# Will this change to a Trainium2 kernel pass its check?

The kernel runs 3 model parts in a row (gte, moonl, ernie) on the 8 cores of one Trainium2 chip. It is written with Tile and Bass and kept as a source tree under src/, which a build step joins into one file. The check builds it, runs it in the instruction-level simulator with the race detector on, and compares the outputs with a reference. The source before the change passes.

## The change

~~~diff
--- a/src/ernie/plan.py
+++ b/src/ernie/plan.py
@@ -3,7 +3,7 @@
 from src.ernie.config import ALL, COLS, HEADS, KEYS, KV, PAIRS, PAST, SEQS, TILES, WIDTH
 def bufs(buf):
     return [
-        buf("ernie_keys", (P, PAIRS, PAST, P), BF16, G_FFN, M_OUT),
+        buf("ernie_keys", (P, PAIRS, PAST, P), BF16, LOAD, M_OUT),
         buf("ernie_vals", (P, PAIRS, PAST, P), BF16, G_FFN, E_ATT),
         buf("ernie_keys_t", (P, PAIRS, PAST, P), BF16, M_OUT, E_ATT),
         buf("ernie_w_q", (P, TILES, 2048), BF16, M_ATT, E_QKV),
--- a/src/gte/attention.py
+++ b/src/gte/attention.py
@@ -2,7 +2,8 @@
 from src.common.exchange import exchange, scatter
 from src.common.kit import Alu, P
 from src.common.softmax import add_rows, diagonal, exponentials, inverse_sums, mix_values, negative_max
-from src.gte.config import ALL, HEADS, KEY_TILES, QUERIES, SCALE, TOKENS, place
+from src.gte.config import KEY_TILES, QUERIES, SCALE, place
+from src.gte.qkv import values
 UNITS = [[(h, q, 128, 0)] for h in range(2) for q in (0, 128)] + [[(0, 256, 64, 0), (1, 256, 64, 64)]]
 UNITS += [[(2, 0, 128, 0)], [(2, 128, 128, 0)], [(2, 256, 64, 0)]]
 def maxima(kit, u):
@@ -24,16 +25,16 @@
                 add_rows(kit, ps[:, first : first + n], diag[:, u, at : at + n], P)
     exponentials(kit, kit.sb("gte_p")[:, head, tile, :], ps[:], SCALE)
 def accumulate(kit, heads, acc, tile):
-    values, p = kit.sb("gte_v"), kit.sb("gte_p")
+    v, p = kit.sb("gte_v"), kit.sb("gte_p")
     for i, head in enumerate(heads):
-        mix_values(kit, acc, i, values[:, tile, head * 64 : head * 64 + 64], p[:, head, tile, :], tile == 0, tile == KEY_TILES - 1, one_bank=False)
+        mix_values(kit, acc, i, v[:, tile, head * 64 : head * 64 + 64], p[:, head, tile, :], tile == 0, tile == KEY_TILES - 1, one_bank=False)
 def finish(kit, acc, out, inverse, rows):
     half = kit.sb("gte_half")
     inverse_sums(kit, inverse, acc[:rows, 1])
     for h in range(2):
         slots = out[:, 4 * h : 4 * h + 4, :].rearrange("p s i -> p (s i)")
         kit.nc.vector.scalar_tensor_tensor(out=slots, in0=acc[:rows, 0], scalar=half[:rows, h : h + 1], in1=inverse, op0=Alu.mult, op1=Alu.mult)
-ORDER = "M4 M0 M1 W00 M2 W01 W02 M3 W03 W04 M5 W10 W11 M6 A0 W12 A1 M7 W13 A2 W14 A3 W20 A4 W21 W22 B0 W23 B1 W24 B2 B3 B4"
+ORDER = "M4 M0 V0 M1 V1 W00 M2 V2 W01 V3 W02 M3 V4 W03 W04 M5 W10 W11 M6 A0 W12 A1 M7 W13 A2 W14 A3 W20 A4 W21 W22 B0 W23 B1 W24 B2 B3 B4"
 def attention(kit):
     acc = rest = None
     with kit.tc.manual_schedule(engines={EngineType.PE}):
@@ -43,6 +44,8 @@
                 maxima(kit, *at)
             elif kind == "W":
                 weights(kit, *at)
+            elif kind == "V":
+                values(kit, *at)
             elif kind == "A":
                 acc = acc or kit.ps(6, [P, 2, 512], banks=2)
                 accumulate(kit, (0, 1), acc[:, :, :QUERIES], *at)
--- a/src/gte/load.py
+++ b/src/gte/load.py
@@ -2,11 +2,11 @@
 import numpy as np
 from src.common.kit import BF16, P, spread
 from src.common.transpose import rows_to_columns
-from src.gte.config import COLS, KEY_TILES, TILES, TOKENS
+from src.gte.config import COLS, KEY_TILES, QUERIES, TILES, TOKENS
 def tokens(kit):
-    rows, tok = kit.sb("gte_rows"), kit.sb("gte_cs_tok")
-    tiles = [(rows, rows[:, tile, :], kit.ins["gte_x"][tile * P : (tile + 1) * P, :]) for tile in range(KEY_TILES)]
-    return tiles, [(tok, tok[:, c], kit.ins[n][:, :].rearrange("(i s) w -> i s w", s=8)) for c, n in enumerate(("gte_cos", "gte_sin"))]
+    tiles, tok = [kit.sb(f"gte_rows{tile}") for tile in range(KEY_TILES)], kit.sb("gte_cs_tok")
+    loads = [(rows, rows[:], kit.ins["gte_x"][tile * P : (tile + 1) * P, :]) for tile, rows in enumerate(tiles)]
+    return loads, [(tok, tok[:, c], kit.ins[n][:, :].rearrange("(i s) w -> i s w", s=8)) for c, n in enumerate(("gte_cos", "gte_sin"))]
 def biases(kit):
     rows, v, loads = kit.sb("gte_bias_rows"), kit.sb("gte_bias_v"), []
     for i, name in enumerate(("gte_b_q", "gte_b_k")):
@@ -37,20 +37,21 @@
         ps = kit.ps(6 + c, [P, 8, TOKENS], BF16)
         for s in range(8):
             nc.tensor.transpose(ps[:, s, :], rep[:, c, s, :], kit.mats["ident"][:TOKENS, :TOKENS])
-        copy(out[:, c, :].rearrange("p (i s) -> p i s", s=8), ps[:].rearrange("p s i -> p i s"))
-    own = out[:].rearrange("p c (i s) -> p c s i", s=8)[:, :, bass.ds(kit.half_act * 4, 4), :]
-    nc.scalar.copy(kit.sb("gte_cs_own")[:].rearrange("p c (s i) -> p c s i", s=4), own)
+        copy(out[:, c, :], ps[:].rearrange("p s i -> p (s i)"))
+    nc.scalar.copy(kit.sb("gte_cs_own")[:], out[:, :, bass.ds(kit.half_act * QUERIES, QUERIES)])
 def bias_columns(kit):
     ps = kit.ps(7, [P, 4], BF16)
     kit.nc.tensor.transpose(ps[:], kit.sb("gte_bias_rows")[:], kit.mats["ident"][:4, :4])
     kit.nc.vector.tensor_copy(kit.sb("gte_bias")[:], ps[:])
 def columns(kit, tile):
-    nc, rows = kit.nc, kit.sb("gte_rows")
+    nc, rows = kit.nc, kit.sb(f"gte_rows{tile}")
     ps = kit.ps(tile % 2, [P, TILES, P], BF16)
     for k in range(TILES):
-        nc.tensor.transpose(ps[:, k, :], rows[:, tile, :].rearrange("t (p k) -> t k p", k=TILES)[:, k, :], kit.mats["ident"])
+        nc.tensor.transpose(ps[:, k, :], rows[:].rearrange("t (p k) -> t k p", k=TILES)[:, k, :], kit.mats["ident"])
     copy = nc.scalar.copy if tile % 2 else nc.vector.tensor_copy
-    copy(kit.sb("gte_cols")[:, :, tile * P : (tile + 1) * P], ps[:])
+    out = kit.sb("gte_cols")[:].rearrange("p k (s i) -> p k s i", s=8)
+    for k in range(0, TILES, 3):
+        copy(out[:, k : k + 3, :, 16 * tile : 16 * tile + 16], ps[:, k : k + 3, :].rearrange("p k (i s) -> p k s i", s=8))
 def own_columns(kit):
     rows_to_columns(kit, kit.sb("gte_x")[:], kit.sb("gte_x_tok")[:], 1)
 
--- a/src/gte/plan.py
+++ b/src/gte/plan.py
@@ -2,7 +2,7 @@
 from src.common.stages import G_ATT, G_END, G_FFN, G_OUT, G_QKV, LOAD, M_ATT, M_OUT
 from src.gte.config import ALL, COLS, GROUPS, HEADS, KEY_TILES, QUERIES, SPAN, SPANS, TILES, TOKENS, WIDTH
 def bufs(buf):
-    weights = [buf(f"gte_w_{w}", (P, TILES, COLS), BF16, LOAD, G_QKV) for w in ("k", "q", "v")]
+    weights = [buf(f"gte_w_{w}", (P, TILES, COLS), BF16, LOAD, G_ATT) for w in ("k", "q", "v")]
     weights += [buf("gte_w_o", (P, GROUPS, WIDTH), BF16, LOAD, G_OUT), buf("gte_w_o_rest", (64, GROUPS, WIDTH), BF16, LOAD, G_OUT)]
     weights += [buf(f"gte_w_{w}", (P, TILES, 384), BF16, LOAD, G_FFN) for w in ("gate", "up")]
     weights += [buf("gte_w_down", (P, 3, WIDTH), BF16, LOAD, G_FFN)]
@@ -16,8 +16,8 @@
             buf(f"gte_recv{s}", (P, 8, TILES * SPAN), BF16, G_FFN, G_END),
         ]
     return weights + spans + [
-        buf("gte_rows", (P, KEY_TILES, WIDTH), BF16, LOAD, G_QKV),
-        buf("gte_cols", (P, TILES, ALL), BF16, LOAD, G_QKV),
+        *(buf(f"gte_rows{tile}", (P, WIDTH), BF16, LOAD, G_QKV) for tile in range(KEY_TILES)),
+        buf("gte_cols", (P, TILES, ALL), BF16, LOAD, G_ATT),
         buf("gte_x_tok", (TOKENS, WIDTH), BF16, LOAD, G_ATT),
         buf("gte_x", (P, TILES, TOKENS), BF16, G_ATT, G_OUT),
         buf("gte_cs_tok", (TOKENS, 2, 8, 32), BF16, LOAD, G_QKV),
@@ -26,7 +26,7 @@
         buf("gte_cs_own", (P, 2, QUERIES), BF16, LOAD, G_QKV),
         buf("gte_bias_rows", (4, P), BF16, LOAD, G_QKV),
         buf("gte_bias", (P, 4), F32, LOAD, G_QKV),
-        buf("gte_bias_v", (1, COLS), BF16, LOAD, G_QKV),
+        buf("gte_bias_v", (1, COLS), BF16, LOAD, G_ATT),
         buf("gte_half", (P, 2), F32, LOAD, G_ATT),
         buf("gte_raw0", (P, 1, QUERIES), BF16, G_QKV, G_QKV),
         buf("gte_raw1", (P, 1, QUERIES), BF16, G_QKV, G_QKV),
--- a/src/gte/qkv.py
+++ b/src/gte/qkv.py
@@ -7,11 +7,8 @@
     nc, cols, w, n = kit.nc, kit.sb("gte_cols"), kit.sb(f"gte_w_{which}"), kit.turn("piece")
     ps = kit.ps(2 + n % 2, [P, 1, QUERIES])
     for k in range(TILES):
-        x, out = cols[:, k, half * QUERIES : (half + 1) * QUERIES], ps[:, 0, :]
-        if which == "q":
-            x = cols[:, k, :].rearrange("p (i s) -> p s i", s=8)[:, bass.ds(kit.half_pe * 4, 4), :]
-            out = out.rearrange("p (s i) -> p s i", s=4)
-        nc.tensor.matmul(out, lhsT=w[:, k, 64 * tile : 64 * tile + P], rhs=x, start=k == 0, stop=k == TILES - 1)
+        own = bass.ds(kit.half_pe * QUERIES, QUERIES) if which == "q" else slice(half * QUERIES, (half + 1) * QUERIES)
+        nc.tensor.matmul(ps[:, 0, :], lhsT=w[:, k, 64 * tile : 64 * tile + P], rhs=cols[:, k, own], start=k == 0, stop=k == TILES - 1)
     raw, column = kit.sb(f"gte_raw{n % 2}"), 2 * (which == "k") + tile
     nc.scalar.activation(raw[:], ps[:], Act.Identity, bias=kit.sb("gte_bias")[:, column : column + 1])
     if which == "k":
@@ -21,9 +18,9 @@
         writes = [(place(h)[1], kit.sb("gte_q")[place(h)[1], h : h + 1, :]) for h in range(HEADS) if place(h)[0] == tile]
         angles = kit.sb("gte_cs_own")
     turn(kit, raw[:], kit.mats["gte_swap"], angles, 4 + n % 2, (f"turn_one{n % 2}", f"turn_two{n % 2}"), writes)
-def _values(kit, tile):
+def values(kit, tile):
     nc, cols, w = kit.nc, kit.sb("gte_cols"), kit.sb("gte_w_v")
-    ps = kit.ps(6 + tile % 2, [P, COLS])
+    ps = kit.ps(tile % 2 + 6, [P, COLS])
     for k in range(TILES):
         nc.tensor.matmul(ps[:], lhsT=cols[:, k, tile * P : (tile + 1) * P], rhs=w[:, k, :], start=k == 0, stop=False)
     nc.tensor.matmul(ps[:], lhsT=kit.ones[0:1, :], rhs=kit.sb("gte_bias_v")[:], start=False, stop=True)
@@ -38,6 +35,4 @@
             _piece(kit, "k", tile, half)
     for tile in range(2):
         _piece(kit, "q", tile, 0)
-    for tile in range(KEY_TILES):
-        _values(kit, tile)
 
--- a/src/schedule.py
+++ b/src/schedule.py
@@ -43,10 +43,14 @@
     tiles, angles = gte_load.tokens(kit)
     stage.stream(None, consts(kit), tiles[:2], gte_load.projection(kit, "k"), tiles[2:], angles, gte_load.biases(kit),
                  gte_load.projection(kit, "q"), gte_load.projection(kit, "v"))
+    kit.me_sync = tc.nc.sync.partition_id()
     stage.fence()
     kit.tables.switch(EXP_LN)
-    stage("gte prepare", set_consts, warm_up(8), gte_load.clear, gte_load.load_own, vec.load, moonl_load.load, ernie_load.load)
-    stage.stream(None, gte_load.output_weight(kit), *weights("gte", "gate", "up", "down"), *weights("moonl", "kv", "lift", "q", "o", "gate", "up", "down"))
+    stage("gte prepare", set_consts, warm_up(8))
+    stage.fence()
+    stage("gte small", gte_load.clear, gte_load.load_own, vec.load, moonl_load.load, ernie_load.load)
+    stage.stream(None, gte_load.output_weight(kit), *weights("gte", "gate", "up", "down"), *weights("moonl", "kv", "lift", "q", "o", "gate", "up", "down"),
+                 "ernie_keys")
     stage("gte qkv", gte_qkv.qkv)
     stage("gte attention", gte_attention.attention)
     stage.fence()
@@ -54,10 +58,9 @@
     stage("gte output", gte_output.output, warm_up(14))
     stage.fence()
     stage("gte ffn", gte_ffn.ffn)
-    kit.me_sync = tc.nc.sync.partition_id()
-    stage.stream("gte_ffn", "ernie_keys", *weights("ernie", "k", "v"), "ernie_vals")
+    stage.stream("gte_ffn", *weights("ernie", "k", "v"), "ernie_vals")
     stage("gte finish", gte_finish.finish)
-    stage("moonl latents", moonl_qkv.normed, moonl_qkv.latents)
+    stage("moonl latents", moonl_qkv.normed, moonl_qkv.latents, warm_up(12))
     stage("moonl lift", moonl_attention.lift)
     stage("moonl queries", moonl_qkv.queries)
     stage.fence()
~~~

## Review

The diff widens lifetimes in src/gte/plan.py (gte_cols, gte_w_k, gte_w_q, gte_w_v, gte_bias_v to G_ATT) and splits gte_rows into per-tile tiles. In src/gte/plan.py, which tiles and stage ranges stand beside the changed ones?

~~~text
$ cat -n src/gte/plan.py | sed -n '1,60p'
1	from src.common.kit import BF16, F32, P
2	from src.common.stages import G_ATT, G_END, G_FFN, G_OUT, G_QKV, LOAD, M_ATT, M_OUT
3	from src.gte.config import ALL, COLS, GROUPS, HEADS, KEY_TILES, QUERIES, SPAN, SPANS, TILES, TOKENS, WIDTH
4	def bufs(buf):
5	    weights = [buf(f"gte_w_{w}", (P, TILES, COLS), BF16, LOAD, G_QKV) for w in ("k", "q", "v")]
6	    weights += [buf("gte_w_o", (P, GROUPS, WIDTH), BF16, LOAD, G_OUT), buf("gte_w_o_rest", (64, GROUPS, WIDTH), BF16, LOAD, G_OUT)]
7	    weights += [buf(f"gte_w_{w}", (P, TILES, 384), BF16, LOAD, G_FFN) for w in ("gate", "up")]
8	    weights += [buf("gte_w_down", (P, 3, WIDTH), BF16, LOAD, G_FFN)]
9	    spans = []
10	    for s in range(len(SPANS)):
11	        spans += [
12	            buf(f"gte_x1_half{s}", (P, TILES * SPAN), BF16, G_OUT, G_FFN),
13	            buf(f"gte_x1_all{s}", (P, 8, TILES * SPAN), BF16, G_ATT, G_FFN),
14	            buf(f"gte_hid{s}", (P, 3, 8 * SPAN), BF16, G_FFN, G_FFN),
15	            buf(f"gte_part{s}", (P, 8, TILES * SPAN), BF16, G_FFN, G_END),
16	            buf(f"gte_recv{s}", (P, 8, TILES * SPAN), BF16, G_FFN, G_END),
17	        ]
18	    return weights + spans + [
19	        buf("gte_rows", (P, KEY_TILES, WIDTH), BF16, LOAD, G_QKV),
20	        buf("gte_cols", (P, TILES, ALL), BF16, LOAD, G_QKV),
21	        buf("gte_x_tok", (TOKENS, WIDTH), BF16, LOAD, G_ATT),
22	        buf("gte_x", (P, TILES, TOKENS), BF16, G_ATT, G_OUT),
23	        buf("gte_cs_tok", (TOKENS, 2, 8, 32), BF16, LOAD, G_QKV),
24	        buf("gte_cs_rep", (TOKENS, 2, 8, P), BF16, LOAD, G_QKV),
25	        buf("gte_cs", (P, 2, ALL), BF16, LOAD, G_QKV),
26	        buf("gte_cs_own", (P, 2, QUERIES), BF16, LOAD, G_QKV),
27	        buf("gte_bias_rows", (4, P), BF16, LOAD, G_QKV),
28	        buf("gte_bias", (P, 4), F32, LOAD, G_QKV),
29	        buf("gte_bias_v", (1, COLS), BF16, LOAD, G_QKV),
30	        buf("gte_half", (P, 2), F32, LOAD, G_ATT),
31	        buf("gte_raw0", (P, 1, QUERIES), BF16, G_QKV, G_QKV),
32	        buf("gte_raw1", (P, 1, QUERIES), BF16, G_QKV, G_QKV),
33	        buf("gte_k", (P, 2, ALL), BF16, G_QKV, G_ATT),
34	        buf("gte_v", (P, KEY_TILES, COLS), BF16, G_QKV, G_ATT),
35	        buf("gte_q", (P, HEADS, QUERIES), BF16, LOAD, G_ATT),
36	        buf("gte_max", (P, 8), F32, LOAD, G_ATT),
37	        buf("gte_diag", (P, 8, P), BF16, G_ATT, G_ATT),
38	        buf("gte_p", (P, HEADS, KEY_TILES, QUERIES), BF16, G_ATT, G_ATT),
39	        buf("gte_inv0", (P, QUERIES), F32, G_ATT, G_ATT),
40	        buf("gte_inv1", (64, QUERIES), F32, G_ATT, G_ATT),
41	        buf("gte_mix", (P, 8, TOKENS), BF16, G_ATT, G_OUT),
42	        buf("gte_mix_rest", (64, 8, TOKENS), BF16, G_ATT, G_OUT),
43	        buf("gte_mix_recv", (P, 8, TOKENS), BF16, LOAD, G_OUT),
44	        buf("gte_mix_rest_recv", (64, 8, TOKENS), BF16, LOAD, G_OUT),
45	        buf("gte_mixed", (P, GROUPS, TOKENS), BF16, G_OUT, G_OUT),
46	        buf("gte_mixed_rest", (64, GROUPS, TOKENS), BF16, G_OUT, G_OUT),
47	        buf("gte_sum1", (P, TILES, TOKENS), F32, G_OUT, G_OUT),
48	        buf("gte_x1", (P, TILES, TOKENS), F32, G_OUT, G_END),
49	        buf("gte_sum2", (P, TILES, TOKENS), F32, G_FFN, G_END),
50	        buf("gte_y", (P, TILES, TOKENS), BF16, G_END, M_OUT),
51	        buf("gte_y_tok", (TOKENS, WIDTH), BF16, M_ATT, M_OUT),
52	        buf("gte_y_all", (TOKENS, 8, WIDTH), BF16, M_ATT, M_OUT),
53	    ]
~~~

src/gte/plan.py lines 5 to 44 showed many LOAD and G_ATT tiles beside the ones that now live to G_ATT, but not where any is placed. buf takes a first and a last stage. Which code places these tiles, and where are the stage numbers, fixed sizes and the arena set?

~~~text
$ grep -rnE 'def buf|arena|Arena|G_QKV|^(PAIRS|PAST|KEYS|TILES|WIDTH|ALL|COLS|KEY_TILES|QUERIES|TOKENS|GROUPS|HEADS|SPANS?|KV|SEQS).* =|def stream|def fence|kit\.sb = |def sb|def ps' src
src/gte/config.py:3:TOKENS = 80
src/gte/config.py:4:SPANS = ((0, 40), (40, 80))
src/gte/config.py:5:SPAN = 40
src/gte/config.py:6:ALL = 640
src/gte/config.py:7:QUERIES = 320
src/gte/config.py:8:WIDTH = 768
src/gte/config.py:9:TILES = 6
src/gte/config.py:10:HEADS = 3
src/gte/config.py:11:GROUPS = 4
src/gte/config.py:12:COLS = 192
src/gte/config.py:13:KEY_TILES = 5
src/gte/plan.py:2:from src.common.stages import G_ATT, G_END, G_FFN, G_OUT, G_QKV, LOAD, M_ATT, M_OUT
src/gte/plan.py:4:def bufs(buf):
src/gte/plan.py:5:    weights = [buf(f"gte_w_{w}", (P, TILES, COLS), BF16, LOAD, G_QKV) for w in ("k", "q", "v")]
src/gte/plan.py:19:        buf("gte_rows", (P, KEY_TILES, WIDTH), BF16, LOAD, G_QKV),
src/gte/plan.py:20:        buf("gte_cols", (P, TILES, ALL), BF16, LOAD, G_QKV),
src/gte/plan.py:23:        buf("gte_cs_tok", (TOKENS, 2, 8, 32), BF16, LOAD, G_QKV),
src/gte/plan.py:24:        buf("gte_cs_rep", (TOKENS, 2, 8, P), BF16, LOAD, G_QKV),
src/gte/plan.py:25:        buf("gte_cs", (P, 2, ALL), BF16, LOAD, G_QKV),
src/gte/plan.py:26:        buf("gte_cs_own", (P, 2, QUERIES), BF16, LOAD, G_QKV),
src/gte/plan.py:27:        buf("gte_bias_rows", (4, P), BF16, LOAD, G_QKV),
src/gte/plan.py:28:        buf("gte_bias", (P, 4), F32, LOAD, G_QKV),
src/gte/plan.py:29:        buf("gte_bias_v", (1, COLS), BF16, LOAD, G_QKV),
src/gte/plan.py:31:        buf("gte_raw0", (P, 1, QUERIES), BF16, G_QKV, G_QKV),
src/gte/plan.py:32:        buf("gte_raw1", (P, 1, QUERIES), BF16, G_QKV, G_QKV),
src/gte/plan.py:33:        buf("gte_k", (P, 2, ALL), BF16, G_QKV, G_ATT),
src/gte/plan.py:34:        buf("gte_v", (P, KEY_TILES, COLS), BF16, G_QKV, G_ATT),
src/ernie/config.py:3:SEQS = 3
src/ernie/config.py:4:ALL = 24
src/ernie/config.py:5:TILES = 8
src/ernie/config.py:6:HEADS = 16
src/ernie/config.py:7:KV = 2
src/ernie/config.py:9:PAST = 11
src/ernie/config.py:10:KEYS = PAST + 1
src/ernie/config.py:11:PAIRS = SEQS * KV
src/ernie/config.py:12:COLS = PAIRS * GROUP
src/ernie/config.py:16:WIDTH = 1024
src/ernie/plan.py:4:def bufs(buf):
src/moonl/config.py:3:TOKENS = 64
src/moonl/config.py:4:SPANS = ((0, 32), (32, 64))
(67 lines in all)
~~~

The printed part showed PAIRS = 6 from SEQS 3 and KV 2, PAST = 11 in src/ernie/config.py, but its 40 lines ended before the placing code. The diff calls kit.sb, kit.ps, stage.stream, stage.fence and partition_id. In which files of src/ are these defined?

~~~text
$ grep -rnE 'def (sb|ps|stream|fence|turn|place|pack|span|alloc\w*|plan|warm_up|exchange|values|weights|load)\(|class |partition_id|half_pe|half_act|me_sync' src
src/gte/config.py:16:def place(head):
src/gte/config.py:18:class FFN:
src/gte/attention.py:17:def weights(kit, head, tile):
src/gte/load.py:41:    own = out[:].rearrange("p c (i s) -> p c s i", s=8)[:, :, bass.ds(kit.half_act * 4, 4), :]
src/gte/qkv.py:12:            x = cols[:, k, :].rearrange("p (i s) -> p s i", s=8)[:, bass.ds(kit.half_pe * 4, 4), :]
src/ernie/config.py:17:class FFN:
src/ernie/load.py:7:    src = kit.ins[name][:, :, :, :].rearrange("(n r) k (p t) e -> r p n k (t e)", r=8, p=P)[kit.me_sync]
src/ernie/load.py:18:def load(kit):
src/ernie/qkv.py:24:def values(kit):
src/moonl/config.py:22:class FFN:
src/moonl/attention.py:35:def weights(kit, head, j):
src/moonl/load.py:12:def load(kit):
src/schedule.py:40:    kit.half_pe, kit.half_act = tc.nc.tensor.partition_id() // 4, tc.nc.scalar.partition_id() // 4
src/schedule.py:41:    kit.me = tc.nc.gpsimd.partition_id()
src/schedule.py:57:    kit.me_sync = tc.nc.sync.partition_id()
src/schedule.py:83:def weights(layer, *names):
src/schedule.py:85:def warm_up(count):
src/schedule.py:89:class Stages:
src/schedule.py:96:    def fence(self):
src/schedule.py:98:    def stream(self, gate, *loads, queue=None):
src/common/kit.py:10:class Kit:
src/common/kit.py:15:    def turn(self, name):
src/common/kit.py:18:    def sb(self, name):
src/common/kit.py:20:    def ps(self, bank, shape, dtype=F32, banks=1):
src/common/arena.py:7:class Buf(NamedTuple):
src/common/arena.py:17:def place(bufs, limit=SBUF_BYTES):
src/common/arena.py:31:class Arena:
src/common/arena.py:39:    def sb(self, name):
src/common/arena.py:44:    def ps(self, bank, shape, dtype, banks=1):
src/common/stream.py:4:class Stream:
src/common/tables.py:3:class Tables:
src/common/rope.py:15:def turn(kit, raw, swap, angles, bank, scratch, writes, rows=None):
src/common/vectors.py:2:class Vectors:
src/common/vectors.py:11:    def load(self, kit):
src/common/vectors.py:15:    def turn(self, kit, bank):
src/common/exchange.py:3:def exchange(kit, moves, lane="a"):
src/build.py:43:class Module:
src/build.py:112:            self.edit(n.lineno, line.index(n.name.encode(), line.index(b"class " if isinstance(n, ast.ClassDef) else b"def ", n.col_offset) + 4), n.name, self.prefix + n.name)
src/build.py:158:def load(name):
src/build.py:181:    def place(name):
~~~

The same diff names may sit in files of src/common. Which files does that folder hold?

~~~text
$ wc -l src/common/*
   48 src/common/arena.py
   37 src/common/consts.py
   15 src/common/exchange.py
   29 src/common/ffn.py
   24 src/common/kit.py
   33 src/common/norm.py
   11 src/common/order.py
   15 src/common/project.py
   25 src/common/rope.py
   16 src/common/scratch.py
   22 src/common/softmax.py
    1 src/common/stages.py
   31 src/common/stream.py
   18 src/common/tables.py
   13 src/common/transpose.py
   23 src/common/vectors.py
  361 total
~~~

Both results pointed to src/common/arena.py: Buf at line 7, place at 17, Arena at 31, with 48 lines in all. The tiles whose last stage moves to G_ATT, and ernie_keys from LOAD, pass through it. How does place pick offsets, and when does it refuse?

~~~text
$ cat -n src/common/arena.py | sed -n '1,48p'
1	import math
2	from typing import NamedTuple
3	from concourse import mybir
4	SBUF_BYTES = 206 * 1024
5	BANK_BYTES = 2048
6	ALIGN = 32
7	class Buf(NamedTuple):
8	    name: str
9	    shape: tuple
10	    dtype: object
11	    born: int
12	    last: int
13	    @property
14	    def bytes(self):
15	        size = math.prod(self.shape[1:]) * mybir.dt.size(self.dtype)
16	        return -(-size // ALIGN) * ALIGN
17	def place(bufs, limit=SBUF_BYTES):
18	    out, done = {}, []
19	    for b in sorted(bufs, key=lambda b: -b.bytes * (b.last - b.born + 1)):
20	        taken = sorted((out[o.name], out[o.name] + o.bytes) for o in done if o.born <= b.last and b.born <= o.last)
21	        at = 0
22	        for low, high in taken:
23	            if at + b.bytes <= low:
24	                break
25	            at = max(at, high)
26	        assert at + b.bytes <= limit, f"no room for {b.name}: {at} + {b.bytes} bytes"
27	        assert b.name not in out, b.name
28	        out[b.name] = at
29	        done.append(b)
30	    return out
31	class Arena:
32	    def __init__(self, tc, stack, bufs):
33	        self.bufs = {b.name: b for b in bufs}
34	        self.offsets = place(bufs)
35	        self.pool = stack.enter_context(tc.sbuf_pool(name="arena", bufs=1))
36	        self.banks = stack.enter_context(tc.psum_pool(name="banks", bufs=1))
37	        self.tiles = {}
38	        self.count = 0
39	    def sb(self, name):
40	        if name not in self.tiles:
41	            b = self.bufs[name]
42	            self.tiles[name] = self.pool.tile(list(b.shape), b.dtype, name=name, offset=self.offsets[name])
43	        return self.tiles[name]
44	    def ps(self, bank, shape, dtype, banks=1):
45	        self.count += 1
46	        size = math.prod(shape[1:]) * mybir.dt.size(dtype)
47	        assert size <= banks * BANK_BYTES and bank + banks <= 8, (bank, shape)
48	        return self.banks.tile(list(shape), dtype, name=f"ps{self.count}", offset=bank * BANK_BYTES)
~~~

The definitions grep pointed to src/schedule.py, which the diff reorders: partition_id at lines 40, 41 and 57, class Stages at 89, fence at 96 and stream at 98. What order do the stages, fences and gated streams give before the change, and what do a fence and a stream do?

~~~text
$ cat -n src/schedule.py | sed -n '32,111p'
32	           ("moonl_g_m", 1024), ("ernie_g_a", 1024), ("ernie_g_m", 1024))
33	def run(tc, ins, outs, stack):
34	    vec = Vectors(VECTORS)
35	    bufs = const_bufs(Buf, E_END) + scratch_bufs(Buf) + vec.bufs(Buf, E_END)
36	    bufs += gte_plan.bufs(Buf) + moonl_plan.bufs(Buf) + ernie_plan.bufs(Buf)
37	    kit = Kit(tc, ins, outs, Arena(tc, stack, bufs))
38	    kit.vec, kit.tables, kit.stream = vec, Tables(kit), Stream(kit)
39	    stage = Stages(kit)
40	    kit.half_pe, kit.half_act = tc.nc.tensor.partition_id() // 4, tc.nc.scalar.partition_id() // 4
41	    kit.me = tc.nc.gpsimd.partition_id()
42	    kit.half = kit.me // 4
43	    tiles, angles = gte_load.tokens(kit)
44	    stage.stream(None, consts(kit), tiles[:2], gte_load.projection(kit, "k"), tiles[2:], angles, gte_load.biases(kit),
45	                 gte_load.projection(kit, "q"), gte_load.projection(kit, "v"))
46	    stage.fence()
47	    kit.tables.switch(EXP_LN)
48	    stage("gte prepare", set_consts, warm_up(8), gte_load.clear, gte_load.load_own, vec.load, moonl_load.load, ernie_load.load)
49	    stage.stream(None, gte_load.output_weight(kit), *weights("gte", "gate", "up", "down"), *weights("moonl", "kv", "lift", "q", "o", "gate", "up", "down"))
50	    stage("gte qkv", gte_qkv.qkv)
51	    stage("gte attention", gte_attention.attention)
52	    stage.fence()
53	    stage("prepare", turn_vectors, gte_load.own_columns, moonl_load.prepare, ernie_load.prepare, warm_up(12))
54	    stage("gte output", gte_output.output, warm_up(14))
55	    stage.fence()
56	    stage("gte ffn", gte_ffn.ffn)
57	    kit.me_sync = tc.nc.sync.partition_id()
58	    stage.stream("gte_ffn", "ernie_keys", *weights("ernie", "k", "v"), "ernie_vals")
59	    stage("gte finish", gte_finish.finish)
60	    stage("moonl latents", moonl_qkv.normed, moonl_qkv.latents)
61	    stage("moonl lift", moonl_attention.lift)
62	    stage("moonl queries", moonl_qkv.queries)
63	    stage.fence()
64	    stage("moonl attention", moonl_attention.attention)
65	    stage.fence()
66	    stage("warm", warm_up(12))
67	    stage("gte send", gte_finish.send)
68	    early, late = ([load] for load in weight(kit, "ernie_w_q", 2))
69	    stage.stream("moonl_queries", early)
70	    stage("moonl output", moonl_output.output, warm_up(14))
71	    stage("ernie keys", ernie_cache.transposes)
72	    stage.fence()
73	    stage("moonl ffn", moonl_ffn.ffn)
74	    stage.stream("moonl_ffn", late, *weights("ernie", "o"))
75	    stage("moonl finish", moonl_finish.finish)
76	    stage("ernie qkv", ernie_qkv.normed, ernie_qkv.queries_and_keys, ernie_qkv.values)
77	    stage("moonl send", moonl_finish.send)
78	    stage.stream("moonl_finish1", *weights("ernie", "gate", "up", "down"))
79	    stage("ernie attention", ernie_attention.attention)
80	    stage("ernie output", ernie_output.output, warm_up(10))
81	    stage("ernie ffn", ernie_ffn.ffn, warm_up(12))
82	    stage("ernie finish", ernie_finish.finish)
83	def weights(layer, *names):
84	    return [f"{layer}_w_{n}" for n in names]
85	def warm_up(count):
86	    return lambda kit: warm(kit, count, 7)
87	def turn_vectors(kit):
88	    kit.vec.turn(kit, 3)
89	class Stages:
90	    def __init__(self, kit):
91	        self.kit = kit
92	    def __call__(self, name, *parts):
93	        with self.kit.nc.named_scope(name.replace(" ", "_")):
94	            for part in parts:
95	                part(self.kit)
96	    def fence(self):
97	        self.kit.tc.no_sync_barrier()
98	    def stream(self, gate, *loads, queue=None):
99	        flat = []
100	        for load in loads:
101	            flat += load_of(self.kit, load) if isinstance(load, str) else load
102	        with self.kit.nc.named_scope(f"stream_{gate}"):
103	            return self.kit.stream.window(f"stream_{gate}", flat, self.kit.marks.get(gate), queue)
104	def load_of(kit, name):
105	    if name in ("ernie_keys", "ernie_vals"):
106	        return ernie_load.cache(kit, name, name.replace("keys", "k_past").replace("vals", "v_past"))
107	    return weight(kit, name)
~~~

The diff moves values into the PE order string of src/gte/attention.py; values in src/gte/qkv.py uses bank tile % 2 + 6, beside acc on bank 6 with 2 banks. Which banks do maxima, weights, accumulate and finish take?

~~~text
$ cat -n src/gte/attention.py | sed -n '1,70p'
1	from concourse.mybir import EngineType
2	from src.common.exchange import exchange, scatter
3	from src.common.kit import Alu, P
4	from src.common.softmax import add_rows, diagonal, exponentials, inverse_sums, mix_values, negative_max
5	from src.gte.config import ALL, HEADS, KEY_TILES, QUERIES, SCALE, TOKENS, place
6	UNITS = [[(h, q, 128, 0)] for h in range(2) for q in (0, 128)] + [[(0, 256, 64, 0), (1, 256, 64, 64)]]
7	UNITS += [[(2, 0, 128, 0)], [(2, 128, 128, 0)], [(2, 256, 64, 0)]]
8	def maxima(kit, u):
9	    nc, q, keys, low = kit.nc, kit.sb("gte_q"), kit.sb("gte_k"), kit.sb("gte_max")
10	    ps = kit.ps(2 * (kit.turn("maxima") % 2), [P, 2, 512], banks=2)
11	    rows = sum(n for _, _, n, _ in UNITS[u])
12	    for head, first, n, at in UNITS[u]:
13	        for half in range(2):
14	            nc.tensor.matmul(ps[at : at + n, half, :QUERIES], lhsT=q[:, head, first : first + n], rhs=keys[:, place(head)[0], half * QUERIES : (half + 1) * QUERIES], start=True, stop=True)
15	    negative_max(kit, low[:rows, u : u + 1], ps[:rows, :, :QUERIES])
16	    diagonal(kit, kit.sb("gte_diag")[:, u, :], low[:, u : u + 1], P)
17	def weights(kit, head, tile):
18	    nc, q, keys, diag = kit.nc, kit.sb("gte_q"), kit.sb("gte_k"), kit.sb("gte_diag")
19	    ps = kit.ps(4 + kit.turn("weights") % 2, [P, QUERIES])
20	    nc.tensor.matmul(ps[:], lhsT=keys[:, place(head)[0], tile * P : (tile + 1) * P], rhs=q[:, head, :], start=True, stop=False, skip_group_check=True)
21	    for u, parts in enumerate(UNITS):
22	        for h, first, n, at in parts:
23	            if h == head:
24	                add_rows(kit, ps[:, first : first + n], diag[:, u, at : at + n], P)
25	    exponentials(kit, kit.sb("gte_p")[:, head, tile, :], ps[:], SCALE)
26	def accumulate(kit, heads, acc, tile):
27	    values, p = kit.sb("gte_v"), kit.sb("gte_p")
28	    for i, head in enumerate(heads):
29	        mix_values(kit, acc, i, values[:, tile, head * 64 : head * 64 + 64], p[:, head, tile, :], tile == 0, tile == KEY_TILES - 1, one_bank=False)
30	def finish(kit, acc, out, inverse, rows):
31	    half = kit.sb("gte_half")
32	    inverse_sums(kit, inverse, acc[:rows, 1])
33	    for h in range(2):
34	        slots = out[:, 4 * h : 4 * h + 4, :].rearrange("p s i -> p (s i)")
35	        kit.nc.vector.scalar_tensor_tensor(out=slots, in0=acc[:rows, 0], scalar=half[:rows, h : h + 1], in1=inverse, op0=Alu.mult, op1=Alu.mult)
36	ORDER = "M4 M0 M1 W00 M2 W01 W02 M3 W03 W04 M5 W10 W11 M6 A0 W12 A1 M7 W13 A2 W14 A3 W20 A4 W21 W22 B0 W23 B1 W24 B2 B3 B4"
37	def attention(kit):
38	    acc = rest = None
39	    with kit.tc.manual_schedule(engines={EngineType.PE}):
40	        for step in ORDER.split():
41	            kind, at = step[0], [int(c) for c in step[1:]]
42	            if kind == "M":
43	                maxima(kit, *at)
44	            elif kind == "W":
45	                weights(kit, *at)
46	            elif kind == "A":
47	                acc = acc or kit.ps(6, [P, 2, 512], banks=2)
48	                accumulate(kit, (0, 1), acc[:, :, :QUERIES], *at)
49	            else:
50	                rest = rest or kit.ps(0, [P, 2, 512], banks=2)
51	                accumulate(kit, (2,), rest[:, :, :QUERIES], *at)
52	            if step == "A4":
53	                finish(kit, acc[:, :, :QUERIES], kit.sb("gte_mix")[:], kit.sb("gte_inv0")[:], P)
54	    exchange(kit, [scatter(kit.sb("gte_mix_recv")[:], kit.sb("gte_mix")[:])], "a")
55	    finish(kit, rest[:, :, :QUERIES], kit.sb("gte_mix_rest")[:], kit.sb("gte_inv1")[:], 64)
56	    exchange(kit, [scatter(kit.sb("gte_mix_rest_recv")[:], kit.sb("gte_mix_rest")[:])], "b")
~~~

place is first fit by bytes times stages lived under 206*1024 bytes; tiles take fixed offsets from the pool. attention puts M on banks 0-3, W on 4-5, acc on 6-7, so V0 to V4 on 6 and 7 precede A0. Open hazards: room at G_ATT, slots placed anew, me_sync on the load queue, the permuted key order, bank 7 for the new warm_up. How does window issue and gate loads?

~~~text
$ cat -n src/common/stream.py | sed -n '1,31p'
1	from src.common.kit import P
2	from src.common.order import wait_for
3	RING = 24
4	class Stream:
5	    def __init__(self, kit):
6	        self.kit, self.next = kit, 0
7	        self.sems = [kit.tc.alloc_semaphore(f"stream{i}") for i in range(RING)]
8	    def window(self, name, loads, gate=None, queue=None):
9	        queue, done, counts = queue or self.kit.nc.sync, {}, [0] * RING
10	        with self.kit.tc.tile_critical(name=name, done=done) as section:
11	            for tile, view, src in loads:
12	                i = self.next % RING
13	                if counts[i]:
14	                    queue.wait_ge(self.sems[i], counts[i])
15	                queue.dma_start(out=view, in_=src).then_inc(self.sems[i], 16)
16	                counts[i] += 16
17	                done[(self.sems[i], counts[i])] = [tile]
18	                self.next += 1
19	        if gate is not None:
20	            wait_for(self.kit, section, gate)
21	        return section
22	def weight(kit, name, parts=1):
23	    w, src = kit.sb(name), kit.ins[name]
24	    full, rest = divmod(src.shape[0], P)
25	    loads, width = [], src.shape[1]
26	    for i in range(parts):
27	        low, high = full * i // parts, full * (i + 1) // parts
28	        loads.append((w, w[:, low:high, :width], src[low * P : high * P, :].rearrange("(k p) n -> p k n", p=P)))
29	    if rest:
30	        loads.append((w, w[:rest, full, :width], src[full * P :, :]))
31	    return loads
~~~

src/schedule.py line 35 adds const, scratch and vector tiles to the plans, so room at G_ATT depends on these and on the moonl and ernie plans. Which tiles of src/common live at stages from LOAD to M_ATT, with which shapes, and what are the stage numbers?

~~~text
$ grep -rnE 'buf\((f?"[^g]|name|n,|self).*|^LOAD|, E_END|^(D|R|LATENT|LIFT|NOPE|ROPE|KEYS|WIDTH|TILES|HEADS|TOKENS|SPAN|ALL|COLS|GROUPS|OWN)[A-Z_]* = .*' src/common
src/common/stages.py:1:(LOAD, G_QKV, G_ATT, G_OUT, G_FFN, G_END, M_QKV, M_ATT, M_OUT, M_FFN, M_END, E_QKV, E_ATT, E_OUT, E_FFN, E_END) = range(16)
src/common/scratch.py:4:    always = LOAD, E_END
src/common/scratch.py:6:        buf("mean", (P, 80), F32, *always),
src/common/scratch.py:7:        buf("rstd0", (P, 80), F32, *always),
src/common/scratch.py:8:        buf("rstd1", (P, 80), F32, *always),
src/common/scratch.py:9:        buf("ffn_act0", (P, 512), F32, *always),
src/common/scratch.py:10:        buf("ffn_act1", (P, 512), F32, *always),
src/common/scratch.py:11:        *(buf(f"turn_{n}{i}", (P, 512), BF16, *always) for n in ("one", "two") for i in range(2)),
src/common/scratch.py:12:        buf("square0", (P, 512), BF16, *always),
src/common/scratch.py:13:        buf("square1", (P, 512), BF16, *always),
src/common/scratch.py:14:        buf("half0", (P, 512), BF16, *always),
src/common/scratch.py:15:        buf("half1", (P, 512), BF16, *always),
src/common/stream.py:3:RING = 24
src/common/consts.py:37:    return [buf("mats", (P, 4, P), BF16, 0, last), buf("ones", (P, P), BF16, 0, last), buf("idle", (P, 512), BF16, 0, last), buf("eps", (P, 2), F32, 0, last)]
src/common/vectors.py:10:        return [buf("vec_rows", (P, P), BF16, 0, 2), buf("vec_cols", (P, self.rows), F32, 0, last)]
src/common/exchange.py:2:GROUPS = [list(range(CORES))]
~~~

Line 36 of src/schedule.py adds moonl_plan.bufs to the same place call, and stream(None) loads the moonl weights before gte qkv. Which moonl tiles are live from LOAD on or are born in G_ATT to M_OUT, with which shapes?

~~~text
$ cat -n src/moonl/plan.py | sed -n '1,70p'
1	from src.common.kit import BF16, F32, P
2	from src.common.stages import E_ATT, E_END, E_FFN, G_ATT, G_END, G_QKV, LOAD, M_ATT, M_END, M_FFN, M_OUT, M_QKV
3	from src.moonl.config import ALL, BLOCKS, DIMS, OWN, SPAN, SPANS, TILES, TOKENS, WIDTH
4	def bufs(buf):
5	    spans = []
6	    for s in range(len(SPANS)):
7	        spans += [
8	            buf(f"moonl_h2_{s}", (P, TILES * SPAN), BF16, M_OUT, M_FFN),
9	            buf(f"moonl_h2_all{s}", (P, 8, TILES * SPAN), BF16, M_ATT, M_FFN),
10	            buf(f"moonl_hid{s}", (P, 3, 8 * SPAN), BF16, M_FFN, M_FFN),
11	            buf(f"moonl_part{s}", (P, 8, TILES * SPAN), BF16, M_FFN, M_END),
12	            buf(f"moonl_recv{s}", (P, 8, TILES * SPAN), BF16, M_FFN, M_END),
13	        ]
14	    return spans + [
15	        buf("moonl_w_kv", (P, TILES, 288), BF16, LOAD, M_QKV),
16	        buf("moonl_w_q", (P, TILES, OWN * DIMS + 32), BF16, LOAD, M_QKV),
17	        buf("moonl_w_lift", (P, 2, 256), BF16, LOAD, M_QKV),
18	        buf("moonl_w_o", (P, TILES, WIDTH), BF16, LOAD, M_OUT),
19	        buf("moonl_w_gate", (P, TILES, 352), BF16, LOAD, M_FFN),
20	        buf("moonl_w_up", (P, TILES, 352), BF16, LOAD, M_FFN),
21	        buf("moonl_w_down", (P, 3, WIDTH), BF16, LOAD, M_FFN),
22	        buf("moonl_cs_tok", (TOKENS, 2, 16), BF16, LOAD, G_ATT),
23	        buf("moonl_cs_rep", (TOKENS, 2, P), BF16, LOAD, G_ATT),
24	        buf("moonl_cs", (P, 2, TOKENS), BF16, LOAD, M_QKV),
25	        buf("moonl_all_tok", (P, 2, BLOCKS, 16), BF16, LOAD, G_ATT),
26	        buf("moonl_all_rep", (P, 2, BLOCKS, P), BF16, LOAD, G_ATT),
27	        buf("moonl_cs_all", (P, 2, ALL), BF16, LOAD, M_QKV),
28	        buf("moonl_masks", (P, 2, P), BF16, LOAD, M_ATT),
29	        buf("moonl_h", (P, TILES, TOKENS), BF16, M_QKV, M_QKV),
30	        buf("moonl_lat", (P, 2 * TOKENS), BF16, M_QKV, M_QKV),
31	        buf("moonl_raw_k", (P, 1, TOKENS), BF16, M_QKV, M_QKV),
32	        buf("moonl_k_rot", (P, TOKENS), BF16, M_QKV, M_QKV),
33	        buf("moonl_raw_q", (P, OWN, ALL), BF16, M_QKV, M_QKV),
34	        buf("moonl_lat_all", (P, 8, 2 * TOKENS), BF16, G_END, M_ATT),
35	        buf("moonl_k_rot_all", (P, 8, TOKENS), BF16, G_END, M_ATT),
36	        buf("moonl_h_all", (P, 8, TILES * TOKENS), BF16, G_END, M_QKV),
37	        buf("moonl_lat_tiles", (P, 2, BLOCKS, P), BF16, M_ATT, M_ATT),
38	        buf("moonl_k", (P, OWN, ALL), BF16, G_QKV, M_ATT),
39	        buf("moonl_q", (P, OWN, ALL), BF16, G_QKV, M_ATT),
40	        buf("moonl_v", (P, BLOCKS, OWN * 64), BF16, M_ATT, M_ATT),
41	        buf("moonl_max", (P, OWN * BLOCKS), F32, M_ATT, M_ATT),
42	        buf("moonl_diag", (P, OWN * BLOCKS, P), BF16, M_ATT, M_ATT),
43	        buf("moonl_p", (P, OWN, BLOCKS, ALL), BF16, M_ATT, M_ATT),
44	        buf("moonl_inv", (P, ALL), F32, M_ATT, M_ATT),
45	        buf("moonl_mix", (P, 8, TOKENS), BF16, M_ATT, M_OUT),
46	        buf("moonl_mix_recv", (P, 8, TOKENS), BF16, M_QKV, M_OUT),
47	        buf("moonl_x1", (P, TILES, TOKENS), F32, M_OUT, M_END),
48	        buf("moonl_y", (P, TILES, TOKENS), BF16, M_END, E_END),
49	        buf("moonl_y_tok", (TOKENS, WIDTH), BF16, E_ATT, E_FFN),
50	        buf("moonl_y_all", (TOKENS, 8, WIDTH), BF16, E_ATT, E_FFN),
51	    ]
~~~

In src/common/stream.py, line 9 sets a window's counts to zero and takes sync, the engine of me_sync, when no queue is given; by lines 12 to 14 a window waits on a ring semaphore only from its 25th load on. Open: ring counts, room with the ernie tiles, other users of gte_rows and of the column order. Which ernie tiles are born before E_QKV, how many loads does the cache make, and who else names the reordered tiles?

~~~text
$ grep -rnE '"gte_rows"|"gte_cols"|"gte_cs_own"|"gte_cs"|"gte_v"|"ernie_keys"|kit\.sb\(name\)|src\[|def cache|ps\(6 \+ tile|marks\[|half_act|buf\(f?"ernie.*, (LOAD|G_[A-Z]*|M_[A-Z]*), |^GROUP =|^(OWN|DIMS|BLOCKS) =' src
src/gte/plan.py:19:        buf("gte_rows", (P, KEY_TILES, WIDTH), BF16, LOAD, G_QKV),
src/gte/plan.py:20:        buf("gte_cols", (P, TILES, ALL), BF16, LOAD, G_QKV),
src/gte/plan.py:25:        buf("gte_cs", (P, 2, ALL), BF16, LOAD, G_QKV),
src/gte/plan.py:26:        buf("gte_cs_own", (P, 2, QUERIES), BF16, LOAD, G_QKV),
src/gte/plan.py:34:        buf("gte_v", (P, KEY_TILES, COLS), BF16, G_QKV, G_ATT),
src/gte/finish.py:16:    wait_for(kit, columns_to_rows(kit, rows[:], kit.sb("gte_y")[:], 3), kit.marks["moonl_queries"])
src/gte/attention.py:27:    values, p = kit.sb("gte_v"), kit.sb("gte_p")
src/gte/load.py:7:    rows, tok = kit.sb("gte_rows"), kit.sb("gte_cs_tok")
src/gte/load.py:29:    return [(w, w[:], src[:P]), (rest, rest[:], src[P:])]
src/gte/load.py:34:    nc, tok, rep, out = kit.nc, kit.sb("gte_cs_tok"), kit.sb("gte_cs_rep"), kit.sb("gte_cs")
src/gte/load.py:41:    own = out[:].rearrange("p c (i s) -> p c s i", s=8)[:, :, bass.ds(kit.half_act * 4, 4), :]
src/gte/load.py:42:    nc.scalar.copy(kit.sb("gte_cs_own")[:].rearrange("p c (s i) -> p c s i", s=4), own)
src/gte/load.py:48:    nc, rows = kit.nc, kit.sb("gte_rows")
src/gte/load.py:53:    copy(kit.sb("gte_cols")[:, :, tile * P : (tile + 1) * P], ps[:])
src/gte/qkv.py:7:    nc, cols, w, n = kit.nc, kit.sb("gte_cols"), kit.sb(f"gte_w_{which}"), kit.turn("piece")
src/gte/qkv.py:19:        angles = kit.sb("gte_cs")[:, :, half * QUERIES : (half + 1) * QUERIES]
src/gte/qkv.py:22:        angles = kit.sb("gte_cs_own")
src/gte/qkv.py:25:    nc, cols, w = kit.nc, kit.sb("gte_cols"), kit.sb("gte_w_v")
src/gte/qkv.py:26:    ps = kit.ps(6 + tile % 2, [P, COLS])
src/gte/qkv.py:30:    nc.scalar.copy(kit.sb("gte_v")[:, tile, :], ps[:])
src/ernie/config.py:8:GROUP = 8
src/ernie/plan.py:6:        buf("ernie_keys", (P, PAIRS, PAST, P), BF16, G_FFN, M_OUT),
src/ernie/plan.py:7:        buf("ernie_vals", (P, PAIRS, PAST, P), BF16, G_FFN, E_ATT),
src/ernie/plan.py:8:        buf("ernie_keys_t", (P, PAIRS, PAST, P), BF16, M_OUT, E_ATT),
src/ernie/plan.py:9:        buf("ernie_w_q", (P, TILES, 2048), BF16, M_ATT, E_QKV),
src/ernie/plan.py:10:        buf("ernie_w_k", (P, TILES, 256), BF16, G_FFN, E_QKV),
src/ernie/plan.py:11:        buf("ernie_w_v", (P, TILES, 256), BF16, G_FFN, E_QKV),
src/ernie/plan.py:12:        buf("ernie_w_o", (P, HEADS, WIDTH), BF16, M_FFN, E_OUT),
src/ernie/plan.py:13:        buf("ernie_w_gate", (P, TILES, 384), BF16, M_END, E_FFN),
src/ernie/plan.py:14:        buf("ernie_w_up", (P, TILES, 384), BF16, M_END, E_FFN),
src/ernie/plan.py:15:        buf("ernie_w_down", (P, 3, WIDTH), BF16, M_END, E_FFN),
src/ernie/plan.py:16:        buf("ernie_cs_row", (1, 2, 64), BF16, LOAD, G_ATT),
src/ernie/plan.py:17:        buf("ernie_cs_rep", (1, 2, P), BF16, LOAD, G_ATT),
src/ernie/plan.py:18:        buf("ernie_cs", (P, 2, SEQS), BF16, LOAD, E_QKV),
src/ernie/plan.py:19:        buf("ernie_new_rows", (4, P), BF16, LOAD, E_ATT),
src/ernie/plan.py:20:        buf("ernie_new_mask", (4, COLS), BF16, LOAD, E_ATT),
src/ernie/cache.py:7:    nc, keys, out = kit.nc, kit.sb("ernie_keys"), kit.sb("ernie_keys_t")
src/ernie/load.py:6:def cache(kit, buffer, name):
src/ernie/load.py:10:    return [(tile, dst[:, n], src[:, n]) for n in range(SEQS)]
src/ernie/load.py:21:        queue.dma_start(out=kit.sb(name)[:], in_=kit.nc.inline_tensor(table, name=name)[:, :])
(52 lines in all)
~~~

src/ernie/load.py line 10 shows three loads. gte_rows has users at lines 7 and 48 of src/gte/load.py. Still open: does tile_critical reset or rebase a ring semaphore that an earlier window raised?

~~~text
$ grep -rnE 'def tile_critical|done(:|=|\[| is|\.items)|def no_sync_barrier|critical.*(sem|clear|reset)|(sem|clear|reset).*critical|def manual_schedule|sem_clear|rebase' lib/concourse
(library or docs, not printed)
~~~

The grep gave, among other lines, the declaration of tile_critical at line 849 and its done argument at 854 in tile_rust.pyi, so whether it resets ring semaphores stays open. The lines read close the column order hazard. Does the changed kernel pass?

## Verdict

1. Change: gte_cols becomes slot-major, the V steps join the PE order, gte_rows is split, and ernie_keys is loaded from LOAD on.
2. Column order: columns writes token i*8+s at s*80+i. The angles take the same order, own queries are one slice of 320, and gte_k and gte_v share it. attention.py lines 8 to 35 show no key mask, so a permuted sum is harmless.
3. Banks: V uses 6 and 7, M 0-3, W 4 and 5. V4 precedes A0, which opens acc on 6-7. gte/qkv.py line 30 copies V by nc.scalar.
4. Lifetimes: gte_cols, gte_w_v and gte_bias_v, which the V steps read, now last to G_ATT, so place keeps G_ATT tiles such as gte_p and gte_x1_all off them.
5. Room: the tiles likely fit below 210944. Not every small tile was summed.
6. Queue: window issues on sync, and me_sync is now set before the window that loads ernie_keys. Its tile is born at LOAD and ends at M_OUT, where ernie keys reads it.
7. Ring: the three key loads move from the third window to the second, so later windows likely keep their places. Reuse across windows happens likely before the change too, but the reset code was not read. This risk weighs most, stays open, and likely comes out clean.
8. The warm_up on bank 7 after latents was not checked against that stage's banks; likely ordered by tile release.

Forecast: passes.

## The check

~~~text
tile_stack_gte_moonl_ernie.py: 43 modules, 1295 lines
Relative error of output 0 in the simulator: 3.716e-03
Relative error of output 1 in the simulator: 6.508e-03
Relative error of output 2 in the simulator: 7.955e-03
1 passed
~~~

## What the pass rests on

The check passed and src/ now holds the change; the verdict's ring question was not answered by those lines. The lifetime of gte_cols, from LOAD to G_ATT, keeps it off tiles born in G_ATT. What do the pages say of a pool tile placed over another's offset?

~~~text
$ grep -rnE 'offset=|overlap.*(tile|slot|pool)|released|release.*(tile|slot)|potentially conflicting|after.*release' docs
(library or docs, not printed)
~~~

The V steps read gte_cols in the PE order of src/gte/attention.py. Which lines hold that order now, and where do V0 to V4 stand against the M and W steps that first write gte_diag and gte_p?

~~~text
$ cat -n src/gte/attention.py | sed -n '8,52p'
8	UNITS += [[(2, 0, 128, 0)], [(2, 128, 128, 0)], [(2, 256, 64, 0)]]
9	def maxima(kit, u):
10	    nc, q, keys, low = kit.nc, kit.sb("gte_q"), kit.sb("gte_k"), kit.sb("gte_max")
11	    ps = kit.ps(2 * (kit.turn("maxima") % 2), [P, 2, 512], banks=2)
12	    rows = sum(n for _, _, n, _ in UNITS[u])
13	    for head, first, n, at in UNITS[u]:
14	        for half in range(2):
15	            nc.tensor.matmul(ps[at : at + n, half, :QUERIES], lhsT=q[:, head, first : first + n], rhs=keys[:, place(head)[0], half * QUERIES : (half + 1) * QUERIES], start=True, stop=True)
16	    negative_max(kit, low[:rows, u : u + 1], ps[:rows, :, :QUERIES])
17	    diagonal(kit, kit.sb("gte_diag")[:, u, :], low[:, u : u + 1], P)
18	def weights(kit, head, tile):
19	    nc, q, keys, diag = kit.nc, kit.sb("gte_q"), kit.sb("gte_k"), kit.sb("gte_diag")
20	    ps = kit.ps(4 + kit.turn("weights") % 2, [P, QUERIES])
21	    nc.tensor.matmul(ps[:], lhsT=keys[:, place(head)[0], tile * P : (tile + 1) * P], rhs=q[:, head, :], start=True, stop=False, skip_group_check=True)
22	    for u, parts in enumerate(UNITS):
23	        for h, first, n, at in parts:
24	            if h == head:
25	                add_rows(kit, ps[:, first : first + n], diag[:, u, at : at + n], P)
26	    exponentials(kit, kit.sb("gte_p")[:, head, tile, :], ps[:], SCALE)
27	def accumulate(kit, heads, acc, tile):
28	    v, p = kit.sb("gte_v"), kit.sb("gte_p")
29	    for i, head in enumerate(heads):
30	        mix_values(kit, acc, i, v[:, tile, head * 64 : head * 64 + 64], p[:, head, tile, :], tile == 0, tile == KEY_TILES - 1, one_bank=False)
31	def finish(kit, acc, out, inverse, rows):
32	    half = kit.sb("gte_half")
33	    inverse_sums(kit, inverse, acc[:rows, 1])
34	    for h in range(2):
35	        slots = out[:, 4 * h : 4 * h + 4, :].rearrange("p s i -> p (s i)")
36	        kit.nc.vector.scalar_tensor_tensor(out=slots, in0=acc[:rows, 0], scalar=half[:rows, h : h + 1], in1=inverse, op0=Alu.mult, op1=Alu.mult)
37	ORDER = "M4 M0 V0 M1 V1 W00 M2 V2 W01 V3 W02 M3 V4 W03 W04 M5 W10 W11 M6 A0 W12 A1 M7 W13 A2 W14 A3 W20 A4 W21 W22 B0 W23 B1 W24 B2 B3 B4"
38	def attention(kit):
39	    acc = rest = None
40	    with kit.tc.manual_schedule(engines={EngineType.PE}):
41	        for step in ORDER.split():
42	            kind, at = step[0], [int(c) for c in step[1:]]
43	            if kind == "M":
44	                maxima(kit, *at)
45	            elif kind == "W":
46	                weights(kit, *at)
47	            elif kind == "V":
48	                values(kit, *at)
49	            elif kind == "A":
50	                acc = acc or kit.ps(6, [P, 2, 512], banks=2)
51	                accumulate(kit, (0, 1), acc[:, :, :QUERIES], *at)
52	            else:
~~~

The docs grep pointed to docs/trainium-docs/programming-models/02-tile.md, where line 48 on hand placed tiles says the first write of a tile waits; lines 17, 26 and 37 of src/gte/attention.py showed M4 writing gte_diag and W00 gte_p before V4. What becomes, by the lines from 44 on, of a read of an old tile after a new one has written its bytes?

~~~text
$ cat -n docs/trainium-docs/programming-models/02-tile.md | sed -n '44,68p'
(library or docs, not printed)
~~~

Line 48 of 02-tile.md answered that a tile's first write waits for the last use of tiles written earlier on its bytes. The diff keeps gte_cols to G_ATT, past V4. With its last stage at G_QKV again, does the build refuse, and with what message?

The last stage G_ATT makes place in src/common/arena.py keep gte_cols off the bytes of tiles born in G_ATT. With G_QKV, gte_p of 9600 bytes or gte_diag may lie on its 7680 bytes. The first write of such a tile waits for V4, the last reader of gte_cols. In ORDER the weights W00 and W02 stand before V4 on PE, W00 needs gte_diag, and W02 takes bank 4 again, which the exponentials of W00 must first empty into gte_p. The waits likely close a cycle.

~~~diff
--- a/src/gte/plan.py
+++ b/src/gte/plan.py
@@ -17,7 +17,7 @@
         ]
     return weights + spans + [
         *(buf(f"gte_rows{tile}", (P, WIDTH), BF16, LOAD, G_QKV) for tile in range(KEY_TILES)),
-        buf("gte_cols", (P, TILES, ALL), BF16, LOAD, G_ATT),
+        buf("gte_cols", (P, TILES, ALL), BF16, LOAD, G_QKV),
         buf("gte_x_tok", (TOKENS, WIDTH), BF16, LOAD, G_ATT),
         buf("gte_x", (P, TILES, TOKENS), BF16, G_ATT, G_OUT),
         buf("gte_cs_tok", (TOKENS, 2, 8, 32), BF16, LOAD, G_QKV),
~~~

Likely a deadlock at the build: Tile's scheduler should stop with a text on tile slots or releases, likely naming gte_cols and gte_p or gte_diag, and the 8 cores should never run.

~~~text
tile_stack_gte_moonl_ernie.py: 43 modules, 1295 lines
Relative error of output 0 in the simulator: 3.716e-03
Relative error of output 1 in the simulator: 6.508e-03
Relative error of output 2 in the simulator: 7.955e-03
1 passed
~~~

The build did not refuse: with gte_cols ending at G_QKV the check passed with the same errors, so first fit likely laid no harmful tile on its bytes. The PE order is the other guard: V0 to V4 use banks 6 and 7 before A0 opens acc there. Does V4 after A0 stop the build?

ORDER places V4, whose PSUM tile takes bank 6 (4 % 2 + 6), before A0, which opens acc on banks 6 and 7. Acc is read last in finish after A4. If V4 stands after A0, its first write to bank 6 waits for the last use of acc, while A1 to A4 stand behind V4 in the manual order of PE. V4 waits for finish and finish waits for A4, which waits for V4. The value tile itself would still be ready before A4 reads it.

~~~diff
--- a/src/gte/attention.py
+++ b/src/gte/attention.py
@@ -34,7 +34,7 @@
     for h in range(2):
         slots = out[:, 4 * h : 4 * h + 4, :].rearrange("p s i -> p (s i)")
         kit.nc.vector.scalar_tensor_tensor(out=slots, in0=acc[:rows, 0], scalar=half[:rows, h : h + 1], in1=inverse, op0=Alu.mult, op1=Alu.mult)
-ORDER = "M4 M0 V0 M1 V1 W00 M2 V2 W01 V3 W02 M3 V4 W03 W04 M5 W10 W11 M6 A0 W12 A1 M7 W13 A2 W14 A3 W20 A4 W21 W22 B0 W23 B1 W24 B2 B3 B4"
+ORDER = "M4 M0 V0 M1 V1 W00 M2 V2 W01 V3 W02 M3 W03 W04 M5 W10 W11 M6 A0 V4 W12 A1 M7 W13 A2 W14 A3 W20 A4 W21 W22 B0 W23 B1 W24 B2 B3 B4"
 def attention(kit):
     acc = rest = None
     with kit.tc.manual_schedule(engines={EngineType.PE}):
~~~

Likely a deadlock at the build: Tile's scheduler should report a cycle or a wait for a tile slot or release between the PSUM tile of V4 on bank 6 and acc; the 8 cores should never run.

~~~text
tile_stack_gte_moonl_ernie.py: 43 modules, 1295 lines
E   concourse.bass_interp.DeadlockException: Deadlock detected!
E   Tile ps41_546 (needed by I-547, InstMatmult from src/gte/qkv.py:25) is waiting for a slot of tag 'offset=12288 bytes=2048 bufs=1 align_bytes=32' of pool 'banks' (bufs=1); live tiles on the bytes of that tag's free slots: ps40_541.
E   If tiles on the same bytes must be live at the same time, give one of them other bytes, for example with offset= or a larger ring window.
Core 0 deadlocked waiting for tile slot ps41_546 (space=PSUM, bytes=262144, tag=Some("offset=12288 bytes=2048 bufs=1 align_bytes=32_banks_98")) in I-547
(cores stuck: [0]; every core's waits and its program are in check.log)
1 failed
~~~

## Why

In src/gte/attention.py, ORDER places V0 to V4, whose PSUM tiles take banks 6 and 7, before A0 opens acc on both. With V4 between A0 and A1, Tile's scheduler stopped the build: ps41_546, needed by the value matmul at src/gte/qkv.py:25, waited at offset 12288 (bank 6) for the live ps40_541, by the order of steps acc. A1 to A4, which acc still needed, stood behind V4 on PE. No run isolates the column order, the stream ring or the room.

The first try took a cycle over the bytes of gte_cols for given, without working out an offset; with its last stage at G_QKV the check still passed, so no such cycle arose.

In these runs the kernel held with all value steps before acc's first step, and failed with V4 between A0 and A1.

Read before the verdict: src/gte/plan.py:1-60, src/common/arena.py:1-48, src/schedule.py:32-111, src/gte/attention.py:1-70, src/common/stream.py:1-31, src/moonl/plan.py:1-70.
